# Will this change to a Trainium2 kernel pass its check?

The kernel runs 3 model parts in a row (unet, mamba780, pythia1b) on the 8 cores of one Trainium2 chip. It is written with Tile and Bass and kept as a source tree under src/, which a build step joins into one file. The check builds it, runs it in the instruction-level simulator with the race detector on, and compares the outputs with a reference. The source before the change passes.

## The change

~~~diff
--- a/src/common/exchange.py
+++ b/src/common/exchange.py
@@ -8,10 +8,12 @@
     return k.pool.remote_dma_broadcast_einops(dst, src, remote_sem=arrived, local_sem=local, rearrange=pattern)
 def arrival(k, n, piece):
     return k.sem(f"ag{n % 2}{piece}")
+def sent(k, n):
+    return k.sem(f"agl{n % 2}"), PIECES * (n // 2 + 1)
 def gather160(k, n, buf, wide, fold, cut, sem, value):
     width = wide.shape[1]
     js = width // 128
-    local = k.sem(f"agl{n}")
+    local = k.sem(f"agl{n % 2}")
     def straight(piece, a, b):
         to_all(k, buf[:, 0:8, a:b], wide[:, a:b], "R p t -> S p R t", arrival(k, n, piece), local)
     k.pool.wait_ge(sem, value - 1)
--- a/src/pythia/output.py
+++ b/src/pythia/output.py
@@ -1,4 +1,4 @@
-from src.common.exchange import deal, to_all
+from src.common.exchange import deal, to_rank0
 from src.common.kernel import ALU
 from src.common.stream import issue_by, loaded
 from src.pythia.config import TOK, UP
@@ -37,7 +37,7 @@
     for g in GROUPS:
         deal(k, s["rv"][:, g], s["po"][32 * g : 32 * g + TOK, :], "R (S a) c -> S (R a) c", k.sem("po.r"), k.sem("mg.l"))
 def rows(k, bank):
-    s, pe, v, p = k.sb, k.pe, k.dve, k.pool
+    s, pe, v, n = k.sb, k.pe, k.dve, TOK // 8
     pe.wait_ge(k.sem("po.r"), 64)
     pe.wait_ge(k.sem("w.b"), 32)
     for lhs, rhs in ((s["pick"][0:TOK, 80:112], lambda g: s["rv"][:, g]), (s["ones_bf"][0:2, 0:32], lambda g: s["pbias"][:, 512 * g : 512 * g + 512])):
@@ -47,7 +47,10 @@
     mm.then_inc(k.sem("po.pe"), 1)
     v.wait_ge(k.sem("po.pe"), 2)
     v.tensor_copy(s["y2s"][:], bank[:]).then_inc(k.sem("po.dv"), 1)
-    p.wait_ge(k.sem("po.dv"), 4)
-    for g in GROUPS:
-        to_all(k, s["y2row"][:, 512 * g : 512 * g + 512], s["y2s"][32 * g : 32 * g + TOK // 8, :], "R a c -> S (R a) c", k.sem("po.y"), k.sem("mg.l"))
+    def moves(r):
+        return [(s["y2row"][n * r : n * r + n, 512 * g : 512 * g + 512], s["y2s"][32 * g : 32 * g + n, :]) for g in GROUPS]
+    for eng in (k.pool, k.act):
+        eng.wait_ge(k.sem("po.dv"), 4)
+    issue_by(k.act, k.sem("po.own"), moves(0))
+    to_rank0(k, moves, "po.y")
 
--- a/src/schedule.py
+++ b/src/schedule.py
@@ -1,6 +1,6 @@
 from concourse import mybir
 from src.common import arena, stream
-from src.common.exchange import GAIN, PIECES, arrival, on_rank0_wait, sends_done
+from src.common.exchange import GAIN, arrival, on_rank0_wait, sends_done, sent
 from src.common.kernel import BF
 from src.common.warm import warm
 from src.common.tables import EXP, GELU, SILU, SQRT, load_table
@@ -10,7 +10,7 @@
 from src.unet.config import TAPS
 def after_sends(k, n, *engs):
     for eng in engs:
-        eng.wait_ge(k.sem(f"agl{n}"), PIECES)
+        eng.wait_ge(*sent(k, n))
 def after_gather(k, n, *engs):
     for eng in engs:
         eng.wait_ge(arrival(k, n, "B"), 16 * (n // 2 + 1))
@@ -200,12 +200,13 @@
     rows.stored(k, 1)
     p_output.rows(k, b[0])
     rows.stored(k, 2)
-    k.pool.wait_ge(k.sem("po.y"), 64)
-    for n in range(5):
-        k.pool.wait_ge(k.sem(f"agl{n}"), PIECES)
-    k.pool.wait_ge(k.sem("mg.l"), 16 * 16)
+    k.pool.wait_ge(k.sem("po.own"), 64)
+    on_rank0_wait(k, "po.y", GAIN, "y2.ok")
+    for n in (3, 4):
+        k.pool.wait_ge(*sent(k, n))
+    k.pool.wait_ge(k.sem("mg.l"), 16 * 12)
     k.pool.wait_ge(k.sem("mr.l"), 16 * 3)
-    sends_done(k, 4)
+    sends_done(k, 5)
 def store(k, out, dram):
     with k.tc.If(k.rank(k.sp) == 0):
         k.nc.sync.dma_start(out=out, in_=dram)
@@ -218,7 +219,7 @@
     y1 = [k.nc.dram_tensor(f"y1_rows{j}", [128, 1536], BF) for j in range(3)]
     with arena.section(k, "unet"):
         unet_layer(k)
-    with arena.section(k, "mamba", [("y0.ok", [y0]), *((f"y1.{j}", [y1[j]]) for j in range(3))]):
+    with arena.section(k, "mamba", [("y0.ok", [y0]), *((f"y1.{j}", [y1[j]]) for j in range(3)), ("y2.ok", [])]):
         mamba_stream(k, y0)
         mamba_layer(k, y0)
         pythia_layer(k, y1)
--- a/src/unet/attention.py
+++ b/src/unet/attention.py
@@ -1,4 +1,4 @@
-from src.common.exchange import PIECES
+from src.common.exchange import sent
 from src.common.kernel import ACT, ALU, AXIS
 from src.common.tables import EXP_LN, load_table
 from src.unet import qkv
@@ -102,7 +102,7 @@
     a.activation(s[rec][:], s[rec][:], ACT.Exp, scale=-1.0).then_inc(ln, 1)
     v.wait_ge(ln, 2 + 2 * i)
     if i == 0:
-        v.wait_ge(k.sem("agl2"), PIECES)
+        v.wait_ge(*sent(k, 2))
     v.tensor_tensor(s[h][:], mixed, s[rec][:], ALU.mult).then_inc(k.sem("un.h"), 1)
 def run(k, act_gap):
     load_table(k, EXP_LN)
--- a/src/unet/conv.py
+++ b/src/unet/conv.py
@@ -1,4 +1,4 @@
-from src.common.exchange import PIECES, arrival, gather160
+from src.common.exchange import arrival, gather160, sent
 from src.common.groupnorm import DVE_STEPS, combine, moments, moments_both
 from src.common.kernel import ACT, ALU, BF
 from src.common.stream import loaded
@@ -33,7 +33,7 @@
 def activate(k, n, src0, src1, func):
     s, a, h = k.sb, k.act, k.sem("un.h")
     if n:
-        a.wait_ge(k.sem(f"agl{n - 1}"), PIECES)
+        a.wait_ge(*sent(k, n - 1))
     a.wait_ge(k.sem("gn.dv"), DVE_STEPS * n + 19)
     a.activation(s["h0"][:], src0, func, bias=s["gn_bi"][:, 0:1], scale=s["gn_sc"][:, 0:1]).then_inc(h, 1)
     a.wait_ge(k.sem("gn.dv"), DVE_STEPS * n + 20)
~~~

## Review

The diff rewrites src/common/exchange.py so that the local semaphores of the gathers fold to two names, agl0 and agl1, and sends the last output through to_rank0. What do gather160, to_rank0, deal, GAIN, PIECES, on_rank0_wait and sends_done do in the unchanged file?

~~~text
$ cat -n src/common/exchange.py | sed -n '1,80p'
1	from concourse.bass import Dst, RemoteDMATransfer
2	from concourse.replica_groups import get_cc_xor_peer_info
3	from src.common.kernel import CORES
4	PIECES = 64
5	def to_all(k, dst, src, pattern, arrived, local, **sizes):
6	    return k.pool.remote_dma_broadcast_einops(dst, src, remote_sem=arrived, local_sem=local, repeat=pattern, sizes=sizes or None)
7	def deal(k, dst, src, pattern, arrived, local):
8	    return k.pool.remote_dma_broadcast_einops(dst, src, remote_sem=arrived, local_sem=local, rearrange=pattern)
9	def arrival(k, n, piece):
10	    return k.sem(f"ag{n % 2}{piece}")
11	def gather160(k, n, buf, wide, fold, cut, sem, value):
12	    width = wide.shape[1]
13	    js = width // 128
14	    local = k.sem(f"agl{n}")
15	    def straight(piece, a, b):
16	        to_all(k, buf[:, 0:8, a:b], wide[:, a:b], "R p t -> S p R t", arrival(k, n, piece), local)
17	    k.pool.wait_ge(sem, value - 1)
18	    straight("A", 0, cut)
19	    k.pool.wait_ge(sem, value)
20	    for h in range(2):
21	        to_all(k, buf[:, 8 + h, 0:width], fold[h : 32 * js : 2, :], "R (j c) t -> S (R c) (j t)", arrival(k, n, "F"), local, j=js)
22	    straight("B", cut, width)
23	def engines(rank):
24	    mask = get_cc_xor_peer_info(rank, rank).peer_dma_mask
25	    return [e for e in range(16) if mask >> e & 1]
26	GAIN = sum(len(engines(r)) for r in range(1, CORES))
27	def to_rank0(k, moves, sem):
28	    for arm in k.pool.switch_core_id(n=128):
29	        r = arm.logical % CORES
30	        if r == 0:
31	            k.pool.nop()
32	            continue
33	        peer = get_cc_xor_peer_info(arm.logical, r)
34	        assert peer.peer_dma_mask == sum(1 << e for e in engines(r))
35	        pieces = [([src], [Dst(dst, rid=peer.peer_routing_id, pnc=peer.peer_pid, write_sem=k.sem(sem))]) for dst, src in moves(r)]
36	        k.pool.remote_dma_fused([RemoteDMATransfer(dma_engine_mask=peer.peer_dma_mask, pieces=pieces)], local_sem=k.sem("p2p"))
37	def on_rank0_wait(k, sem, value, ready):
38	    for arm in k.pool.switch_core_id(n=128):
39	        if arm.logical % CORES == 0:
40	            k.pool.wait_ge(k.sem(sem), value)
41	        else:
42	            k.pool.nop()
43	    k.pool.nop().then_inc(k.sem(ready), 1)
44	def sends_done(k, calls):
45	    for arm in k.pool.switch_core_id(n=128):
46	        r = arm.logical % CORES
47	        if r:
48	            k.pool.wait_ge(k.sem("p2p"), calls * len(engines(r)))
49	        else:
50	            k.pool.nop()
~~~

The lines show gather160 issuing four sends on one local semaphore, and to_rank0 putting all pieces of a rank in one fused transfer counted on p2p. From the hunks of src/schedule.py: which waits stand at the end of the run, and how do sections and the store of the output fit together?

~~~text
$ cat -n src/schedule.py | sed -n '163,242p'
163	    p_norm.variance(k, b[6][:, 336:360])
164	    load_table(k, EXP)
165	    rows.partial_pe(k, 7, b[7], rows.copied(k, 0))
166	    rows.partial_pe(k, 8, b[5], rows.copied(k, 1))
167	    p_norm.affine(k, 0, "ha")
168	    p_norm.affine(k, 1, "hm")
169	    p_output.begin(k)
170	    k.pe.wait_ge(*rows.copied(k, 2))
171	    for i, out in enumerate((b[4][:, 0:48], b[4][:, 48:96], b[6][:, 0:48])):
172	        p_qkv.project(k, i, out)
173	    rows.copy(k, 7, b[7])
174	    rows.copy(k, 8, b[5])
175	    rows.partial_send(k, 2)
176	    on_rank0_wait(k, "un.rows", GAIN, "y0.ok")
177	    k.pe.wait_ge(*rows.copied(k, 3))
178	    p_qkv.finish(k, b[4][:, 0:96], b[6][:, 0:48], b[0])
179	    k.pe.wait_ge(*rows.copied(k, 5))
180	    p_attention.scores(k, b[3], b[1])
181	    p_attention.softmax(k, b[1])
182	    rows.squares_scale(k)
183	    ffn.up(k, b[0], range(0, 4))
184	    k.pe.wait_ge(k.sem("pq.dv"), 3)
185	    p_attention.turn(k, b[3], b[4])
186	    p_attention.mix(k, b[6])
187	    ffn.up(k, b[0], range(4, 8))
188	    load_table(k, GELU)
189	    ffn.gelu(k, b[0])
190	    for j, bank in ((0, b[2]), (1, b[7])):
191	        rows.finish(k, j, bank, rows.copied(k, 8))
192	        rows.send(k, y1[j], j)
193	    p_output.partial(k, b[1])
194	    p_output.send(k, b[1])
195	def last_rows(k, y1):
196	    b = k.ps
197	    rows.finish(k, 2, b[5])
198	    rows.send(k, y1[2], 2)
199	    rows.stored(k, 0)
200	    rows.stored(k, 1)
201	    p_output.rows(k, b[0])
202	    rows.stored(k, 2)
203	    k.pool.wait_ge(k.sem("po.y"), 64)
204	    for n in range(5):
205	        k.pool.wait_ge(k.sem(f"agl{n}"), PIECES)
206	    k.pool.wait_ge(k.sem("mg.l"), 16 * 16)
207	    k.pool.wait_ge(k.sem("mr.l"), 16 * 3)
208	    sends_done(k, 4)
209	def store(k, out, dram):
210	    with k.tc.If(k.rank(k.sp) == 0):
211	        k.nc.sync.dma_start(out=out, in_=dram)
212	def run(k):
213	    arena.place(k, unet.PLAN)
214	    arena.place(k, mamba.PLAN)
215	    arena.place(k, pythia.PLAN)
216	    arena.banks(k)
217	    y0 = k.nc.dram_tensor("y0_rows", [512, 1280], BF)
218	    y1 = [k.nc.dram_tensor(f"y1_rows{j}", [128, 1536], BF) for j in range(3)]
219	    with arena.section(k, "unet"):
220	        unet_layer(k)
221	    with arena.section(k, "mamba", [("y0.ok", [y0]), *((f"y1.{j}", [y1[j]]) for j in range(3))]):
222	        mamba_stream(k, y0)
223	        mamba_layer(k, y0)
224	        pythia_layer(k, y1)
225	        last_rows(k, y1)
226	        p_output.biases(k)
227	        k.sp.wait_ge(*stream.loaded(k, pythia.L_DN1))
228	    with k.tc.manual_schedule(engines={mybir.EngineType.SP}):
229	        for half in (slice(0, 640), slice(640, 1280)):
230	            store(k, k.outs[0][:, half], y0[:, half])
231	        for j, i in enumerate(rows.BLOCKS):
232	            store(k, k.outs[1][128 * i : 128 * i + 128], y1[j][:, :])
233	        k.nc.sync.dma_start(out=k.outs[2], in_=k.sb["y2row"][:])
~~~

The lines show that line 233 stores y2row to the third output with no rank test, while lines 230 and 232 go through store, which tests rank 0; the section takes pairs of semaphore and tensors. Following y2row, po.y, po.dv, y2s, p2p, mg.l and issue_by from the diff: where are they placed, written and waited for?

~~~text
$ grep -rnE 'y2row|y2s|po\.(y|dv|own)|p2p|mg\.l|issue_by|to_rank0|sends_done' src
src/mamba/output.py:38:    here, sent = k.sem("mg.r24"), k.sem("mg.l")
src/mamba/rows.py:1:from src.common.exchange import GAIN, deal, on_rank0_wait, to_rank0
src/mamba/rows.py:10:    deal(k, s["rx"][:, :, 0:1280], s["xt"][:, 0:3], "R (S a) i c -> S a i (R c)", k.sem("mr.x"), k.sem("mg.l"))
src/mamba/rows.py:28:        deal(k, k.sb["ssr"][32 * n : 32 * n + ROWS], k.sb["ssq"][:], "R (S a) i -> S a R i", k.sem("mr.s"), k.sem("mg.l"))
src/mamba/rows.py:76:    to_rank0(k, moves, f"mo.rows{j}")
src/pythia/output.py:3:from src.common.stream import issue_by, loaded
src/pythia/output.py:8:    k.dve.tensor_scalar(k.sb["eye8"][:], k.sb["eye"][:], 0.125, None, ALU.mult).then_inc(k.sem("po.dv"), 1)
src/pythia/output.py:9:    k.dve.memset(k.sb["mixT"][:, :, TOK:32], 0.0).then_inc(k.sem("po.dv"), 1)
src/pythia/output.py:12:    issue_by(k.sp, k.sem("w.b"), [(k.sb["pbias"][i : i + 1, :], k.ins[f"pythia1b_{x}"].unsqueeze(0)) for i, x in enumerate(("b_o", "b_down"))])
src/pythia/output.py:18:    for wait in ((k.sem("po.dv"), 2), (k.sem("pn.ac"), 1), loaded(k, L_PO), (k.sem("pa.dv"), 11)):
src/pythia/output.py:33:    s, v, p, dv = k.sb, k.dve, k.pool, k.sem("po.dv")
src/pythia/output.py:38:        deal(k, s["rv"][:, g], s["po"][32 * g : 32 * g + TOK, :], "R (S a) c -> S (R a) c", k.sem("po.r"), k.sem("mg.l"))
src/pythia/output.py:49:    v.tensor_copy(s["y2s"][:], bank[:]).then_inc(k.sem("po.dv"), 1)
src/pythia/output.py:50:    p.wait_ge(k.sem("po.dv"), 4)
src/pythia/output.py:52:        to_all(k, s["y2row"][:, 512 * g : 512 * g + 512], s["y2s"][32 * g : 32 * g + TOK // 8, :], "R a c -> S (R a) c", k.sem("po.y"), k.sem("mg.l"))
src/pythia/plan.py:12:PLAN += pack("UA", 1280, [("y2row", (TOK, 2048), BF)])
src/pythia/plan.py:19:PLAN += pack("MA", 0, [("rv", (TOK, 4, 512), BF), ("po", (P, 512), BF), ("y2s", (P, 512), BF), ("smx", (TOK, 4), F32)])
src/schedule.py:3:from src.common.exchange import GAIN, PIECES, arrival, on_rank0_wait, sends_done
src/schedule.py:32:    stream.issue_by(k.pool, k.sem("w.qkv"), pythia.attention(k, "q", 0, 8))
src/schedule.py:37:    stream.issue_by(k.act, k.sem("w.v"), unet.value(k))
src/schedule.py:38:    stream.issue_by(k.act, k.sem("w.o"), unet.out(k))
src/schedule.py:42:    stream.issue_by(k.pool, k.sem("w.qkv"), pythia.attention(k, "q", 8, 16))
src/schedule.py:48:    stream.issue_by(k.pool, k.sem("w.dt"), mamba.dt_loads(k))
src/schedule.py:49:    stream.issue_by(k.pool, k.sem("w.qkv"), pythia.attention(k, "v", 0, 8))
src/schedule.py:98:    stream.issue_by(k.pool, k.sem("w.qkv"), pythia.attention(k, "k", 0, 16) + pythia.attention(k, "v", 8, 16))
src/schedule.py:203:    k.pool.wait_ge(k.sem("po.y"), 64)
src/schedule.py:206:    k.pool.wait_ge(k.sem("mg.l"), 16 * 16)
src/schedule.py:208:    sends_done(k, 4)
src/schedule.py:233:        k.nc.sync.dma_start(out=k.outs[2], in_=k.sb["y2row"][:])
src/common/stream.py:14:def issue_by(eng, sem, parts):
src/common/exchange.py:27:def to_rank0(k, moves, sem):
src/common/exchange.py:36:        k.pool.remote_dma_fused([RemoteDMATransfer(dma_engine_mask=peer.peer_dma_mask, pieces=pieces)], local_sem=k.sem("p2p"))
src/common/exchange.py:44:def sends_done(k, calls):
src/common/exchange.py:48:            k.pool.wait_ge(k.sem("p2p"), calls * len(engines(r)))
src/unet/output.py:1:from src.common.exchange import gather160, to_rank0
src/unet/output.py:31:    to_rank0(k, lambda r: [(rows_view(dram)[:, :, MINE * r : MINE * r + MINE], k.sb["xt"][:])], "un.rows")
src/unet/load.py:3:from src.common.stream import issue_by
src/unet/load.py:20:    issue_by(k.act, k.sem("w.c1"), taps(k, 1, TAPS[2:])[0])
~~~

The shared local semaphores of the gathers remain open from the diff: agl0 now serves even n and agl1 odd n. Which lines in src issue gathers and wait for their sends, and where is section of arena defined?

~~~text
$ grep -rnE 'agl|after_sends|gather160\(|after_gather|PIECES|def section|conv\.activate|activate\(k, n|activate\(k' src
src/mamba/conv.py:21:def activate(k, x):
src/schedule.py:3:from src.common.exchange import GAIN, PIECES, arrival, on_rank0_wait, sends_done
src/schedule.py:11:def after_sends(k, n, *engs):
src/schedule.py:13:        eng.wait_ge(k.sem(f"agl{n}"), PIECES)
src/schedule.py:14:def after_gather(k, n, *engs):
src/schedule.py:27:    after_gather(k, 0, k.act)
src/schedule.py:31:    after_gather(k, 0, k.sp, k.pool)
src/schedule.py:35:    after_sends(k, 1, k.sp, k.act)
src/schedule.py:41:    after_sends(k, 1, k.pool)
src/schedule.py:44:    after_gather(k, 2, k.sp)
src/schedule.py:47:    after_gather(k, 2, k.pool)
src/schedule.py:64:    after_gather(k, 4, k.sp)
src/schedule.py:92:        m_conv.activate(k, x)
src/schedule.py:104:        m_conv.activate(k, x)
src/schedule.py:205:        k.pool.wait_ge(k.sem(f"agl{n}"), PIECES)
src/common/arena.py:27:def section(k, name, ready=(), engines=("pe", "act", "dve", "pool", "sp")):
src/common/exchange.py:4:PIECES = 64
src/common/exchange.py:11:def gather160(k, n, buf, wide, fold, cut, sem, value):
src/common/exchange.py:14:    local = k.sem(f"agl{n}")
src/unet/output.py:15:    gather160(k, 4, s["yT"], s["x0"][:, 0:384], s["x1"], CUT, y, 2)
src/unet/conv.py:1:from src.common.exchange import PIECES, arrival, gather160
src/unet/conv.py:33:def activate(k, n, src0, src1, func):
src/unet/conv.py:36:        a.wait_ge(k.sem(f"agl{n - 1}"), PIECES)
src/unet/conv.py:42:    gather160(k, n, k.sb[buf], k.sb["h0"][:], k.sb["h1"], CUT, k.sem("un.h"), 2 * n + 2)
src/unet/conv.py:54:    activate(k, 0, wide, fold, ACT.Silu)
src/unet/conv.py:67:    activate(k, 1, wide, fold, ACT.Silu)
src/unet/conv.py:80:    activate(k, 2, s["xn0"][:], s["xn1"][:], ACT.Identity)
src/unet/attention.py:1:from src.common.exchange import PIECES
src/unet/attention.py:105:        v.wait_ge(k.sem("agl2"), PIECES)
~~~

The lists show the gathers at src/unet/conv.py:42 and src/unet/output.py:15, y2row packed at src/pythia/plan.py:12 in region UA, and the third output read from y2row at line 233 with no rank test. Hazards: unwritten y2row rows on ranks 1 to 7; UA bytes of older tenants; agl sums; mg.l and p2p totals. How does arena place tensors and what does a pair like y2.ok with an empty list do?

~~~text
$ cat -n src/common/arena.py | sed -n '1,60p'
1	from contextlib import contextmanager
2	from src.common.kernel import BF, F32, P
3	BASE, END = 16640, 229344
4	SIZES = dict(CONST=8192, UW=33280, UG=23040, UA=19968, MO=9216, PK=49152, MA=27648, MW=29696, YT=7680, SPARE=4832)
5	START, _at = {}, BASE
6	for _name, _size in SIZES.items():
7	    START[_name] = _at
8	    _at += _size
9	assert _at <= END and not any(x % 256 for x in START.values()), START
10	def pack(region, byte, tensors):
11	    rows = []
12	    for name, shape, dtype in tensors:
13	        size = 2 if dtype == BF else 4
14	        for n in shape[1:]:
15	            size *= n
16	        rows.append((name, shape, dtype, region, byte))
17	        byte += (size + 31) // 32 * 32
18	    assert byte <= SIZES[region], (region, name, byte)
19	    return rows
20	def place(k, plan):
21	    for name, shape, dtype, region, byte in plan:
22	        k.sb[name] = k.nc.alloc_sbuf_tensor_at(name, list(shape), dtype, offset=START[region] + byte)
23	def banks(k):
24	    for i in range(8):
25	        k.ps[i] = k.nc.alloc_psum_tensor(f"bank{i}", [P, 512], F32)
26	@contextmanager
27	def section(k, name, ready=(), engines=("pe", "act", "dve", "pool", "sp")):
28	    k.sb.touched, k.ps.touched, done = frozenset(), frozenset(), {}
29	    with k.tc.tile_critical(name=name, done=done):
30	        yield
31	        tiles = [t[:] for t in (*(k.sb[n] for n in sorted(k.sb.touched)), *(k.ps[i] for i in sorted(k.ps.touched)))]
32	        for e in engines:
33	            fin = k.sem(f"{name}.{e}")
34	            getattr(k, e).nop().then_inc(fin, 1)
35	            done[(fin, 1)] = tiles
36	        for sem, tensors in ready:
37	            done[(k.sem(sem), 1)] = [t[:] for t in tensors]
~~~

The list names src/pythia/plan.py:12 as the place of y2row, region UA at offset 1280, and line 19 as the place of rv, po and y2s. Which other tensors of this plan lie in UA or MA?

~~~text
$ cat -n src/pythia/plan.py | sed -n '1,40p'
1	from src.common.arena import pack
2	from src.common.kernel import BF, F32, P
3	from src.mamba.plan import L_KP, LOADS as MAMBA_LOADS
4	from src.pythia.config import CHUNKS, HEAD, NROWS, OWN, TOK, UP
5	PLAN = pack("PK", 0, [("kT", (P, 2, TOK, 128), BF), ("pwq", (P, CHUNKS, HEAD), BF), ("pwk", (P, CHUNKS, HEAD), BF), ("pwv", (P, CHUNKS, HEAD), BF),
6	                      ("vp", (P, TOK, HEAD), BF)])
7	PLAN += pack("MA", 0, [("kp", (P, TOK, HEAD), BF)])
8	PLAN += pack("UW", 0, [("wup", (P, CHUNKS, 128 * UP), BF)])
9	PLAN += pack("UW", 0, [("pbias", (2, 2048), BF)])
10	PLAN += [("wdown", (P, UP, 2048), BF, "MW", 0), ("pwo", (P, 2, 2048), BF, "MW", 32768)]
11	PLAN += pack("SPARE", 3584, [("prow", (NROWS, 128), BF), ("pcol", (P, NROWS), F32), ("rot", (64, 64), BF)])
12	PLAN += pack("UA", 1280, [("y2row", (TOK, 2048), BF)])
13	PLAN += pack("UA", 6400, [
14	    ("xT", (P, CHUNKS, TOK), BF), ("ha", (P, CHUNKS, TOK), BF), ("hm", (P, CHUNKS, TOK), BF), ("pgain", (P, 4, CHUNKS, TOK), BF), ("pt1", (P, CHUNKS, TOK), BF),
15	    ("xf", (P, OWN, TOK), F32), ("xsq", (P, OWN, TOK), BF), ("xh", (P, OWN, TOK), BF), ("rsb", (P, TOK), F32), ("lnm", (P, TOK), F32), ("lnr", (P, TOK), F32),
16	    ("dgs", (TOK, TOK), F32), ("qk", (P, 2, 2, TOK), BF), ("vT", (P, 2, TOK), F32), ("prod", (P, 2, TOK), F32), ("sS", (P, TOK), F32),
17	    ("pe1", (TOK, 130), BF), ("pT", (P, TOK), BF), ("dg2", (TOK, 2, TOK), F32), ("rp", (P, 2, TOK), F32), ("mixT", (P, 2, 32), BF),
18	    ("upb", (P, UP, TOK), F32), ("hid", (P, UP, TOK), BF), ("eye8", (P, 128), BF)])
19	PLAN += pack("MA", 0, [("rv", (TOK, 4, 512), BF), ("po", (P, 512), BF), ("y2s", (P, 512), BF), ("smx", (TOK, 4), F32)])
20	L_VP, L_UP0, L_UP1, L_PO, L_DN0, L_DN1 = range(MAMBA_LOADS, MAMBA_LOADS + 6)
21	def _thirds(dst, src, cuts):
22	    return [(dst[:, a:b], src[:, a:b]) for a, b in zip(cuts, cuts[1:])]
23	def _rows(x):
24	    return x.rearrange("(k p) n -> p k n", p=128)
25	def early(k):
26	    past = k.ins["pythia1b_k_past"].rearrange("b o s e -> s (b o) e")
27	    return [_thirds(k.sb["kp"], past, (0, 8, 16, 24))]
28	def attention(k, x, a, b):
29	    return [(k.sb[f"pw{x}"][:, a:b], _rows(k.ins[f"pythia1b_w_{x}"])[:, a:b])]
30	def values(k):
31	    return [_thirds(k.sb["vp"], k.ins["pythia1b_v_past"].rearrange("b o s e -> s (b o) e"), (0, 8, 16, 24))]
32	def up(k, half):
33	    cuts = (0, 3, 6, 8) if half == 0 else (8, 11, 14, 16)
34	    return [_thirds(k.sb["wup"], _rows(k.ins["pythia1b_w_up"]), cuts)]
35	def down(k, half):
36	    cuts = (0, 2, 3, 4) if half == 0 else (4, 6, 7, 8)
37	    return [_thirds(k.sb["wdown"], _rows(k.ins["pythia1b_w_down"]), cuts)]
38	def out(k):
39	    o, w = _rows(k.ins["pythia1b_w_o"]), k.sb["pwo"]
40	    return [[(w[:, 0], o[:, 0]), (w[:, 1, 0:1024], o[:, 1, 0:1024]), (w[:, 1, 1024:2048], o[:, 1, 1024:2048])]]
~~~

y2row sits in region UA according to the list, and the diff leaves part of it unwritten on ranks 1 to 7. Which tensors of src/unet do the plan lines put in UA, at which offsets, so that their bytes may lie below y2row?

~~~text
$ cat -n src/unet/plan.py | sed -n '1,45p'
1	from concourse import bass
2	from src.common.kernel import BF, F32, P
3	from src.unet.config import CHUNKS, MINE, POS
4	PLAN = [
5	    ("eye", (P, 128), F32, "CONST", 0),
6	    ("groups", (P, 512), BF, "CONST", 512),
7	    ("groups_f", (P, 512), F32, "UA", 14944),
8	    ("eye_bf", (P, 128), BF, "CONST", 2560),
9	    ("ones_bf", (P, 128), BF, "CONST", 2816),
10	    ("wc1", (P, CHUNKS, 3, MINE), BF, "UW", 0),
11	    ("wc2", (P, CHUNKS, 3, MINE), BF, "UW", 9600),
12	    ("wq", (P, CHUNKS, 192), BF, "UW", 19200),
13	    ("wk", (P, CHUNKS, 192), BF, "UW", 23040),
14	    ("wv", (P, CHUNKS, MINE), BF, "UW", 26880),
15	    ("wo", (P, CHUNKS, MINE), BF, "UW", 30080),
16	    ("gA", (P, CHUNKS, POS), BF, "UG", 0),
17	    ("gB", (P, CHUNKS, POS), BF, "UG", 10240),
18	    ("xt", (P, 4, MINE), BF, "UA", 0),
19	    ("x0", (P, 512), BF, "UA", 1280),
20	    ("x1", (P, 128), BF, "UA", 2304),
21	    ("xn0", (P, 512), F32, "UA", 2560),
22	    ("xn1", (P, 128), F32, "UA", 4608),
23	    ("h0", (P, 512), BF, "UA", 5120),
24	    ("h1", (P, 128), BF, "UA", 6144),
25	    ("vrow", (16, MINE), BF, "UA", 6400),
26	    ("vrow4", (16, 128), BF, "UA", 6720),
27	    ("vec", (P, 11, 2), F32, "UA", 6976),
28	    ("gn_st", (P, 12), F32, "UA", 7072),
29	    ("gn_mv", (P, 4), F32, "UA", 7136),
30	    ("gn_gm", (P, 4), F32, "UA", 7168),
31	    ("gn_hi", (P, 4), BF, "CONST", 1536),
32	    ("gn_lo", (P, 4), BF, "CONST", 1568),
33	    ("gn_ms", (P, 2), F32, "CONST", 1600),
34	    ("gn_sc", (P, 2), F32, "UA", 7200),
35	    ("gn_bi", (P, 2), F32, "UA", 7232),
36	    ("brow", (4, 128), BF, "UA", 7264),
37	    ("brv", (1, MINE), BF, "UA", 7520),
38	    ("bcol", (P, 4), F32, "UA", 7840),
39	    ("bvb", (P, MINE), F32, "UA", 7872),
40	    ("q0", (P, 512), BF, "UA", 8512),
41	    ("k0", (P, 512), BF, "UA", 9536),
42	    ("qs", (P, 256), BF, "UA", 10560),
43	    ("ks", (P, 512), BF, "UA", 11072),
44	    ("v0", (P, 4, MINE), BF, "UA", 12096),
45	    ("negm", (P, 3, 4), BF, "UA", 13376),
~~~

The plans put y2row over UA bytes 1280 to 5376, above x0, x1, xn0, xn1 and the head of h0; section passes the pair for y2.ok as an empty tile list in done. to_rank0 names po.y in each of four pieces, while on_rank0_wait waits for GAIN once. Which lines decide how often a fused transfer raises write_sem, how done is checked, and how unwritten reads are reported?

~~~text
$ grep -rnE 'def remote_dma_fused|write_sem|def tile_critical|class RemoteDMATransfer|[Uu]ninit|unwritten|never written|stale' lib/concourse
(library or docs, not printed)
~~~

The rows of ranks 1 to 7 left unwritten in y2row, the per piece count of po.y and the empty list for y2.ok stay open from the diff. What do the pages on the chip and on Tile and Bass say of write_sem in fused sends, of done in a critical section, and of reads of unwritten memory?

~~~text
$ grep -rnE 'remote_dma_fused|write_sem|tile_critical|[Uu]ninit|unwritten|never written|stale' docs
(library or docs, not printed)
~~~

docs/trainium-docs/programming-models/02-tile.md line 140 has an empty list in done in an example, so the one for y2.ok is likely allowed; lib/concourse/timeline_sim.py line 176 has a switch that checks uninitialized reads. The list did not reach write_sem. Which library lines say how often write_sem rises in a fused transfer, and how a read counts as uninitialized or as another tensor's?

~~~text
$ grep -rnE 'write_sem.*(once|piece|per|last|inc)|(per|each|last|every) (piece|dst|transfer).*sem|def .*uninit|[Uu]ninitialized (read|SBUF|memory)|another tensor|def remote_dma_fused|def .*poison' lib/concourse
(library or docs, not printed)
~~~

The list gave both places: lib/concourse/bass_interp_rust.pyi lines 462 to 465 on reads of unwritten bytes or of another tensor, and lib/concourse/tile.py lines 1141 to 1156 on write_sem. How does the interpreter treat such a read, and is the check on by default, given that line 233 reads y2row on each rank?

~~~text
$ cat -n lib/concourse/bass_interp_rust.pyi | sed -n '425,484p'
(library or docs, not printed)
~~~

The last grep of lib/concourse pointed also to lib/concourse/tile.py lines 1141 and 1156 for remote_dma_fused. With four pieces per transfer naming po.y, as the changed rows passes to to_rank0, how much does po.y gain per transfer, and so does the wait for GAIN cover every piece?

~~~text
$ cat -n lib/concourse/tile.py | sed -n '1138,1195p'
(library or docs, not printed)
~~~

lib/concourse/bass_interp_rust.pyi describes a check, on by default, that raises when a read meets unwritten bytes or bytes of another tensor. How often write_sem rises in the sends of to_rank0 stays open. What remains is the run: does the ungated read of y2row at src/schedule.py line 233 fail on ranks 1 to 7?

## Verdict

1. The change sends y2s to rank 0 with to_rank0, copies each core's own rows locally, and folds five agl semaphores into two.
2. Before, to_all in src/pythia/output.py line 52 delivered the rows of each rank to every rank, and the wait for 64 on po.y held on each core. The whole of y2row was written everywhere.
3. Now a rank other than 0 writes into its own y2row the first TOK // 8 rows, through moves(0). The other rows arrive on rank 0 alone.
4. This weighs most: src/schedule.py line 233 still copies the whole of y2row to the third output with no rank test, unlike store at line 210. On ranks 1 to 7 the remaining rows get no write through y2row, which starts at UA 1280 and shares bytes with x0, x1, xn0, xn1 and h0 (src/pythia/plan.py line 12; src/unet/plan.py lines 19 to 23). The interpreter's check, on by default, raises on unwritten bytes or another tensor's, so the read likely fails.
5. po.y: all four pieces of a transfer name it; GAIN, which sums the engines of ranks 1 to 7 (src/common/exchange.py line 26), likely covers them.
6. y2.ok has an empty list in done, as one key has in an example of the Tile page; likely accepted.
7. agl: src/unet/conv.py line 36 and src/unet/attention.py line 105 wait for gathers 0, 1 and 2, likely before the next one of the same parity; their full order was not read and stays open.
8. mg.l drops four sends and its wait drops 4 * 16. The gain of each send and the p2p total stay open, likely right.

Forecast: bad read.

## The check

~~~text
tile_stack_unet_mamba780_pythia1b.py: 39 modules, 1891 lines
E   concourse.bass_interp.WorkerFailure: Worker process crashed during simulation: 2 (exit code 1), 3 (exit code 1), 4 (exit code 1), 5 (exit code 1), 6 (exit code 1), 7 (exit code 1)
E   Worker 2 raised RuntimeError: Attempt to read data for sbuf tensor timed_kernel/y2row_226 (id: 138) accessed memory that's potentially conflicting with
E     - timed_kernel/x0_108 (debug: Some(OpDebugInfo(OpDebugInfoData { op_name: None, tensorizer_id: None, filename: Some("tile_stack_unet_mamba780_pythia1b.py"), lineno: Some(158), bass_funcname: Some("common_arena__place"), kernel_name: Some("test_tile_stack_unet_mamba780_pythia1b:timed_kernel"), 
E     - timed_kernel/x1_109 (debug: Some(OpDebugInfo(OpDebugInfoData { op_name: None, tensorizer_id: None, filename: Some("tile_stack_unet_mamba780_pythia1b.py"), lineno: Some(158), bass_funcname: Some("common_arena__place"), kernel_name: Some("test_tile_stack_unet_mamba780_pythia1b:timed_kernel"), 
E     - timed_kernel/xrow_175 (debug: Some(OpDebugInfo(OpDebugInfoData { op_name: None, tensorizer_id: None, filename: Some("tile_stack_unet_mamba780_pythia1b.py"), lineno: Some(158), bass_funcname: Some("common_arena__place"), kernel_name: Some("test_tile_stack_unet_mamba780_pythia1b:timed_kernel"), 
E    [len(self.mem_ids) = 166]
E   caused by RuntimeError: in instruction I-5903: OpDebugInfo(OpDebugInfoData { op_name: None, tensorizer_id: None, filename: Some("tile_stack_unet_mamba780_pythia1b.py"), lineno: Some(1881), bass_funcname: Some("schedule__run"), kernel_name: Some("test_tile_stack_unet_mamba780_pythia1b:timed_kernel"), 
E   (The other workers' errors are in this exception's `raised`, and on stderr.)
1 failed
~~~

## Finding the cause

The output answers yes: a read of y2row in schedule__run conflicts with x0, x1 and xrow on workers 2 to 7, which are ranks 1 to 6. Which lines of src now hold the outs stores, and does anything else read y2row or the third output?

~~~text
$ grep -rnE 'outs\b|y2row|def rank|xrow|y2\.ok|po\.own' src
src/main.py:8:def tile_stack_unet_mamba780_pythia1b_kernel(tc, ins, outs):
src/main.py:9:    schedule.run(Kernel(tc, ins, outs))
src/mamba/output.py:10:    wide, fold, x = bank_a[:].bitcast(BF), bank_b[:].bitcast(BF), s["xrow"]
src/mamba/output.py:21:    s, pe, a, x = k.sb, k.pe, k.act, k.sb["xrow"]
src/mamba/plan.py:20:PLAN += pack("UA", 2560, [("xrow", (LAST, CH), BF), ("xres", (P, 12, LAST), BF)])
src/pythia/output.py:51:        return [(s["y2row"][n * r : n * r + n, 512 * g : 512 * g + 512], s["y2s"][32 * g : 32 * g + n, :]) for g in GROUPS]
src/pythia/output.py:54:    issue_by(k.act, k.sem("po.own"), moves(0))
src/pythia/plan.py:12:PLAN += pack("UA", 1280, [("y2row", (TOK, 2048), BF)])
src/schedule.py:203:    k.pool.wait_ge(k.sem("po.own"), 64)
src/schedule.py:204:    on_rank0_wait(k, "po.y", GAIN, "y2.ok")
src/schedule.py:222:    with arena.section(k, "mamba", [("y0.ok", [y0]), *((f"y1.{j}", [y1[j]]) for j in range(3)), ("y2.ok", [])]):
src/schedule.py:231:            store(k, k.outs[0][:, half], y0[:, half])
src/schedule.py:233:            store(k, k.outs[1][128 * i : 128 * i + 128], y1[j][:, :])
src/schedule.py:234:        k.nc.sync.dma_start(out=k.outs[2], in_=k.sb["y2row"][:])
src/common/kernel.py:14:    def __init__(self, tc, ins, outs):
src/common/kernel.py:17:        self.ins, self.outs = {n: x[:] for n, x in ins.items()}, [x[:] for x in outs]
src/common/kernel.py:24:    def rank(self, eng):
~~~

The rank of each failing worker matters, since the list stops at worker 7 while rank 7 would read the same rows. Which lines of check.log name workers, y2row or the race detector?

~~~text
$ grep -rnE 'Worker [0-9]+ raised|y2row|RaceCondition|SemaphoreRace|waiting for Sem' check.log
17:RuntimeError: in instruction I-5903: OpDebugInfo(OpDebugInfoData { op_name: None, tensorizer_id: None, filename: Some("tile_stack_unet_mamba780_pythia1b.py"), lineno: Some(1881), bass_funcname: Some("schedule__run"), kernel_name: Some("test_tile_stack_unet_mamba780_pythia1b:timed_k
33:RuntimeError: Attempt to read data for sbuf tensor timed_kernel/y2row_226 (id: 138) accessed memory that's potentially conflicting with
39:RuntimeError: in instruction I-5903: OpDebugInfo(OpDebugInfoData { op_name: None, tensorizer_id: None, filename: Some("tile_stack_unet_mamba780_pythia1b.py"), lineno: Some(1881), bass_funcname: Some("schedule__run"), kernel_name: Some("test_tile_stack_unet_mamba780_pythia1b:timed_k
55:RuntimeError: Attempt to read data for sbuf tensor timed_kernel/y2row_226 (id: 138) accessed memory that's potentially conflicting with
61:RuntimeError: in instruction I-5903: OpDebugInfo(OpDebugInfoData { op_name: None, tensorizer_id: None, filename: Some("tile_stack_unet_mamba780_pythia1b.py"), lineno: Some(1881), bass_funcname: Some("schedule__run"), kernel_name: Some("test_tile_stack_unet_mamba780_pythia1b:timed_k
77:RuntimeError: Attempt to read data for sbuf tensor timed_kernel/y2row_226 (id: 138) accessed memory that's potentially conflicting with
83:RuntimeError: in instruction I-5903: OpDebugInfo(OpDebugInfoData { op_name: None, tensorizer_id: None, filename: Some("tile_stack_unet_mamba780_pythia1b.py"), lineno: Some(1881), bass_funcname: Some("schedule__run"), kernel_name: Some("test_tile_stack_unet_mamba780_pythia1b:timed_k
99:RuntimeError: Attempt to read data for sbuf tensor timed_kernel/y2row_226 (id: 138) accessed memory that's potentially conflicting with
105:RuntimeError: in instruction I-5903: OpDebugInfo(OpDebugInfoData { op_name: None, tensorizer_id: None, filename: Some("tile_stack_unet_mamba780_pythia1b.py"), lineno: Some(1881), bass_funcname: Some("schedule__run"), kernel_name: Some("test_tile_stack_unet_mamba780_pythia1b:timed_
121:RuntimeError: Attempt to read data for sbuf tensor timed_kernel/y2row_226 (id: 138) accessed memory that's potentially conflicting with
127:RuntimeError: in instruction I-5903: OpDebugInfo(OpDebugInfoData { op_name: None, tensorizer_id: None, filename: Some("tile_stack_unet_mamba780_pythia1b.py"), lineno: Some(1881), bass_funcname: Some("schedule__run"), kernel_name: Some("test_tile_stack_unet_mamba780_pythia1b:timed_
143:RuntimeError: Attempt to read data for sbuf tensor timed_kernel/y2row_226 (id: 138) accessed memory that's potentially conflicting with
162:E   Worker 2 raised RuntimeError: Attempt to read data for sbuf tensor timed_kernel/y2row_226 (id: 138) accessed memory that's potentially conflicting with
[cut]
~~~

The failing read lies in schedule__run, while the broadcast that the diff replaced by to_rank0 stood in rows of src/pythia/output.py. What do the lines from the end of last_rows to the last store look like in the changed file?

~~~text
$ cat -n src/schedule.py | sed -n '195,236p'
195	def last_rows(k, y1):
196	    b = k.ps
197	    rows.finish(k, 2, b[5])
198	    rows.send(k, y1[2], 2)
199	    rows.stored(k, 0)
200	    rows.stored(k, 1)
201	    p_output.rows(k, b[0])
202	    rows.stored(k, 2)
203	    k.pool.wait_ge(k.sem("po.own"), 64)
204	    on_rank0_wait(k, "po.y", GAIN, "y2.ok")
205	    for n in (3, 4):
206	        k.pool.wait_ge(*sent(k, n))
207	    k.pool.wait_ge(k.sem("mg.l"), 16 * 12)
208	    k.pool.wait_ge(k.sem("mr.l"), 16 * 3)
209	    sends_done(k, 5)
210	def store(k, out, dram):
211	    with k.tc.If(k.rank(k.sp) == 0):
212	        k.nc.sync.dma_start(out=out, in_=dram)
213	def run(k):
214	    arena.place(k, unet.PLAN)
215	    arena.place(k, mamba.PLAN)
216	    arena.place(k, pythia.PLAN)
217	    arena.banks(k)
218	    y0 = k.nc.dram_tensor("y0_rows", [512, 1280], BF)
219	    y1 = [k.nc.dram_tensor(f"y1_rows{j}", [128, 1536], BF) for j in range(3)]
220	    with arena.section(k, "unet"):
221	        unet_layer(k)
222	    with arena.section(k, "mamba", [("y0.ok", [y0]), *((f"y1.{j}", [y1[j]]) for j in range(3)), ("y2.ok", [])]):
223	        mamba_stream(k, y0)
224	        mamba_layer(k, y0)
225	        pythia_layer(k, y1)
226	        last_rows(k, y1)
227	        p_output.biases(k)
228	        k.sp.wait_ge(*stream.loaded(k, pythia.L_DN1))
229	    with k.tc.manual_schedule(engines={mybir.EngineType.SP}):
230	        for half in (slice(0, 640), slice(640, 1280)):
231	            store(k, k.outs[0][:, half], y0[:, half])
232	        for j, i in enumerate(rows.BLOCKS):
233	            store(k, k.outs[1][128 * i : 128 * i + 128], y1[j][:, :])
234	        k.nc.sync.dma_start(out=k.outs[2], in_=k.sb["y2row"][:])
~~~

The lines answer that line 234 of src/schedule.py copies y2row without the rank test that lines 231 and 233 get from store, that the greps list it as the one load of y2row, and that xrow lies at UA 2560 in src/mamba/plan.py. Does the same test on line 234 let the kernel pass?

The message names a read of y2row at bytes last written through x0, x1 and xrow, in schedule__run, on workers 2 to 7. y2row begins at UA 1280 (src/pythia/plan.py line 12); x0 and x1 lie at UA 1280 and 2304 (src/unet/plan.py), xrow at UA 2560 (src/mamba/plan.py line 20). Since the change, rows in src/pythia/output.py sends each rank's rows to rank 0 alone, and another rank writes by moves(0) only the first TOK // 8 rows of its y2row. The last line of src/schedule.py, line 234, still copies all rows of y2row to the third output on every rank, whereas the stores at lines 231 and 233 pass through store, which tests rank 0. The replaced to_all in rows had filled y2row on every rank.

~~~diff
--- a/src/schedule.py
+++ b/src/schedule.py
@@ -231,5 +231,5 @@
             store(k, k.outs[0][:, half], y0[:, half])
         for j, i in enumerate(rows.BLOCKS):
             store(k, k.outs[1][128 * i : 128 * i + 128], y1[j][:, :])
-        k.nc.sync.dma_start(out=k.outs[2], in_=k.sb["y2row"][:])
+        store(k, k.outs[2], k.sb["y2row"][:])
 
~~~

The kernel likely passes: ranks 1 to 7 skip the copy, and rank 0 reads y2row after its Pool has waited for 64 on po.own and GAIN on po.y. The remaining doubt is the folded agl counts and the totals of mg.l and p2p, which the failed run did not report.

~~~text
tile_stack_unet_mamba780_pythia1b.py: 39 modules, 1891 lines
Relative error of output 0 in the simulator: 2.766e-03
Relative error of output 1 in the simulator: 4.697e-03
Relative error of output 2 in the simulator: 5.557e-03
1 passed
~~~

## Why

The change replaced to_all in rows of src/pythia/output.py by to_rank0 plus a local copy, moves(0). On ranks other than 0 y2row then received only its first TOK // 8 rows, yet the last line of src/schedule.py still copied all of y2row to the third output without a rank test. Workers 2 to 7 crashed; the printed message of worker 2 names that read and x0, x1 and xrow, which share UA bytes with y2row. Sending the copy through store, which tests rank 0, was the sole edit, and the kernel then passed with the folded agl semaphores and the new counts in place.

In these runs, copying y2row out held where every copying rank had all its rows filled, and failed where ranks copied rows that were no longer sent to them.

Read before the verdict: src/common/exchange.py:1-80, src/schedule.py:163-242, src/common/arena.py:1-60, src/pythia/plan.py:1-40, src/unet/plan.py:1-45, lib/concourse/bass_interp_rust.pyi:425-484, lib/concourse/tile.py:1138-1195.
